# Will this change to a Trainium2 kernel pass its check?

The kernel runs 3 model parts in a row (starcoder3, gmlpb, pe) on the 8 cores of one Trainium2 chip. It is written with Tile and Bass and kept as a source tree under src/, which a build step joins into one file. The check builds it, runs it in the instruction-level simulator with the race detector on, and compares the outputs with a reference. The source before the change passes.

## The change

~~~diff
--- a/src/common/vectors.py
+++ b/src/common/vectors.py
@@ -17,8 +17,9 @@
         for name, source in names:
             self.at[name] = (page, self.used[page], len(blocks))
             for first, size in blocks:
-                row, at = rows[self.used[page] : self.used[page] + 1, 0:size], self.k.pid * own + first
-                dmas.append((row, self.k.ins[source][bass.ds(at, size)].unsqueeze(0)))
+                for col in range(0, 128, size):
+                    row = rows[self.used[page] : self.used[page] + 1, col : col + size]
+                    dmas.append((row, self.k.ins[source][bass.ds(self.k.pid * own + first, size)].unsqueeze(0)))
                 self.used[page] += 1
         assert self.used[page] <= 128
         return dmas
--- a/src/gmlpb/config.py
+++ b/src/gmlpb/config.py
@@ -4,4 +4,5 @@
 KT = WIDTH // P
 OWN = HALF // CORES
 BLOCKS = ((0, 128), (128, 64))
+WIDE = 256
 
--- a/src/gmlpb/features.py
+++ b/src/gmlpb/features.py
@@ -1,8 +1,7 @@
 from src.common.kern import ACT, OP
 from src.common.norm_rows import inverse_root
 from src.common.order import section
-from src.common.rows import by_tile, natural
-from src.gmlpb.config import BLOCKS, KT, OWN, P, TILES
+from src.gmlpb.config import BLOCKS, CORES, KT, OWN, P, TILES, WIDE
 def gates(k, b):
     m = k.mem
     with section(k, f"gm_gates{b}"):
@@ -27,14 +26,13 @@
 def values(k, b):
     m = k.mem
     with section(k, f"gm_values{b}"):
-        for i, (first, size) in enumerate(BLOCKS):
-            psum = k.bank(4 + i)[0:size, :]
+        for i in range(2):
+            psum = k.bank(4 + i)
             for kt in range(KT):
-                h = natural(m[f"gm_h{b}{kt // (KT // 2)}"][:, kt % (KT // 2), :, :], 0, TILES)
-                w = m[f"gm_wv{b}"][:, kt, first : first + size]
-                last = k.pe.matmul(by_tile(psum), w, h, start=kt == 0, stop=kt == KT - 1)
+                h = m[f"gm_h{b}{kt // (KT // 2)}"][:, kt % (KT // 2), :, :].rearrange("q c r -> q (c r)")
+                last = k.pe.matmul(psum, m[f"gm_wv{b}"][:, kt, P * i : P * i + P], h, start=kt == 0, stop=kt == KT - 1)
             k.ACT.wait(k.PE.mark(last))
-            out, bias = m[f"gm_u{i}"][:], k.vec(f"gm_bv{b}", i)[0:size]
+            out, bias = m[f"gm_u{i}"][:], k.vec(f"gm_bv{b}", i)
             k.over(k.ACT.mark(k.act.activation(out, psum, ACT.Gelu_apprx_tanh, bias=bias, scale=1.0)), 4 + i, f"gm_u{i}")
 def normalize(k, b):
     m, roots = k.mem, []
@@ -50,35 +48,37 @@
             for i in range(2):
                 t = 2 * half + i
                 args = mv[:, t, 0:1], mv[:, t, 1:2], OP.subtract, OP.mult
-                done = k.DVE.mark(k.dve.tensor_scalar(m[f"gm_n{half}"][:, i, :], m["gm_v"][:, t, :], *args))
+                for out, first in ((slice(0, OWN), 0), (slice(OWN, WIDE), BLOCKS[1][0])):
+                    done = k.DVE.mark(k.dve.tensor_scalar(m[f"gm_n{half}"][:, i, out], m["gm_v"][:, t, first:], *args))
             k.over(done, f"gm_n{half}")
 def mix(k, b):
     m = k.mem
     with section(k, f"gm_mix{b}"):
         for half in range(2):
-            for i, (first, size) in enumerate(BLOCKS):
-                psum = k.bank(4 + i)[0:size, :]
+            for i in range(2):
                 for j in range(2):
-                    n, w = m[f"gm_n{half}"][:, j, first : first + size], m[f"gm_wposT{b}"][:, 2 * half + j, :]
-                    last = k.pe.matmul(psum, n, w, start=half + j == 0, stop=half + j == 2)
+                    n, w = m[f"gm_n{half}"][:, j, P * i : P * i + P], m[f"gm_wposT{b}"][:, 2 * half + j, :]
+                    last = k.pe.matmul(k.bank(4 + i), n, w, start=half + j == 0, stop=half + j == 2)
                 if half:
-                    gate(k, b, i, size, psum, k.PE.mark(last))
-def gate(k, b, i, size, psum, ready):
+                    gate(k, b, i, k.PE.mark(last))
+def gate(k, b, i, ready):
     m = k.mem
     k.DVE.wait(ready)
-    z, c, gain = m[f"gm_z{i}"][:], m[f"gm_c{b}{i}"][:], k.vec(f"gm_gs{b}", i)[0:size]
-    k.over(k.DVE.mark(k.dve.scalar_tensor_tensor(z, psum, gain, c, OP.mult, OP.add)), 4 + i)
+    z, c, gain = m[f"gm_z{i}"][:], m[f"gm_c{b}{i}"][:], k.vec(f"gm_gs{b}", i)
+    k.over(k.DVE.mark(k.dve.scalar_tensor_tensor(z, k.bank(4 + i), gain, c, OP.mult, OP.add)), 4 + i)
     k.DVE.wait_own()
     k.over(k.DVE.mark(k.dve.tensor_tensor(z, z, m[f"gm_u{i}"][:], OP.mult)), f"gm_z{i}")
-def output(k, b):
+def send(k, b, meet):
+    m, pattern = k.mem, "R q (S f) -> S q R f"
+    meet.scatter(m[f"gm_zr{b}0"][:], m["gm_z0"][:], pattern)
+    half, received = BLOCKS[1][1], m[f"gm_zr{b}1"]
+    pairs = [(received[:half, 1:, :], m["gm_z1"][:half, :], None), (received[half:, :CORES, :], m["gm_z1"][half:, :], None)]
+    meet.exchanges(pairs, rearrange=pattern)
+def output(k, b, psum):
     m = k.mem
-    with section(k, f"gm_output{b}"):
-        for i in range(2):
-            for t in range(TILES):
-                z, w = m[f"gm_z{i}"][:, P * t : P * t + P], m[f"gm_wout{b}{i}"][:]
-                last = k.PE.mark(k.pe.matmul(k.bank(t), z, w, start=i == 0, stop=i == 1))
-                if i:
-                    line, copy = ((k.ACT, k.act.copy), (k.DVE, k.dve.tensor_copy))[t % 2]
-                    line.wait(last)
-                    k.over(line.mark(copy(m[f"gm_part{t}"][:], k.bank(t))), t, f"gm_part{t}")
+    pairs = [(m[f"gm_zr{b}0"][:, r, :], m[f"gm_wouta{b}"][:, r, :]) for r in range(CORES)]
+    pairs += [(m[f"gm_zr{b}1"][:, 2 * i + 1, :], m[f"gm_woutb{b}"][:, i, :]) for i in range(CORES // 2)]
+    for i, (z, w) in enumerate(pairs):
+        last = k.pe.matmul(psum, z, w, start=i == 0, stop=i == len(pairs) - 1)
+    return last
 
--- a/src/gmlpb/layer.py
+++ b/src/gmlpb/layer.py
@@ -13,11 +13,13 @@
         turn_vectors(k, 1, 5, scaled=[("pe_b_q", SCALE)])
 def weights(k):
     for b in range(2):
-        k.stream.send(loads.w_in(k, b) + loads.w_out(k, b) + [loads.positions(k, b)])
+        k.stream.send(loads.w_in(k, b) + [loads.positions(k, b)])
     k.stream.send(loads.late_biases(k))
+    for b in range(2):
+        k.stream.send(loads.w_out(k, b))
 def buffers(k, b):
     m = k.mem
-    return [m[f"gm_h{b}0"][:], m[f"gm_h{b}1"][:], m[f"gm_allstats{b}"][:]] + [m[f"gm_recv{b}{t}"][:] for t in range(TILES)]
+    return [m[f"gm_{name}"][:] for name in (f"h{b}0", f"h{b}1", f"allstats{b}", f"zr{b}0", f"zr{b}1")]
 def block(k, b, x, meet, late):
     m = k.mem
     rows.stats(k, b, x)
@@ -47,18 +49,16 @@
     warm(k, 2, f"mix{b}", bank=3)
     features.normalize(k, b)
     features.mix(k, b)
-    features.output(k, b)
-    pairs = [(m[f"gm_recv{b}{t}"][:], m[f"gm_part{t}"][:]) for t in range(TILES)]
-    for some in (pairs[:2], pairs[2:3], pairs[3:]):
-        meet.scatter_rows(*some)
+    features.send(k, b, meet)
     k.rest.fill(f"gm_parts{b}")
 def run(k):
     m = k.mem
     rows_ = lambda t: m["sc_y0" if t < TILES else "sc_y0_last"][16 * t : 16 * t + 16, :]
     low = Output(k, "y0_low", rows_, 512, k.outs[0][:, 0:512], range(TILES + 1))
     outs = buffers(k, 0) + buffers(k, 1) + k.rest.buffers(range(2)) + [low.all[:]]
-    with meeting(k, outs, n=len(outs) - 3) as meet:
+    with meeting(k, outs, n=len(outs) - 1, phases=2, roots=1) as meet:
         block(k, 0, lambda: m["sc_y0"][0:ROWS, :], meet, lambda: low.send(meet))
+        meet.phase_over()
         pe_layer.early_loads(k)
         rows.collect(k, 0, "gm_x")
         block(k, 1, lambda: m["gm_x"][:], meet, lambda: k.rest.send(meet, range(2)))
--- a/src/gmlpb/loads.py
+++ b/src/gmlpb/loads.py
@@ -1,5 +1,5 @@
 from concourse import bass
-from src.gmlpb.config import BLOCKS, HALF, OWN, P, ROWS
+from src.gmlpb.config import BLOCKS, HALF, OWN, P, ROWS, WIDE
 def vectors(k):
     pairs = []
     for b in range(2):
@@ -21,20 +21,22 @@
         row = k.ins[f"gmlpb_b_out{b}"][:].unsqueeze(0).to_broadcast([ROWS, 512])
         out.append((f"gm_bo{b}", [(k.mem[f"gm_bo{b}"][:], row)]))
         row = k.ins[f"gmlpb_b_pos{b}"].rearrange("p o -> o p").to_broadcast([P, 512])
-        out.append((f"gm_bp{b}", [(k.mem[f"gm_bp{b}"][:], row)]))
+        out.append((f"gm_bpos{b}", [(k.mem[f"gm_bpos{b}"][:], row)]))
     return out
 def positions(k, b):
     return f"gm_wpos{b}", [(k.mem[f"gm_wpos{b}"][:], k.ins[f"gmlpb_w_pos{b}"].rearrange("(t q) p -> q t p", q=P))]
 def w_in(k, b):
     w = k.ins[f"gmlpb_w_in{b}"].rearrange("(k p) f -> p k f", p=P)
-    loads = []
-    for name, first in (("wg", HALF), ("wv", 0)):
-        loads.append((f"gm_{name}{b}", [(k.mem[f"gm_{name}{b}"][:], w[:, :, bass.ds(k.pid * OWN + first, OWN)])]))
-    return loads
+    gates, values = k.mem[f"gm_wg{b}"], k.mem[f"gm_wv{b}"]
+    cols = lambda first, size: w[:, :, bass.ds(k.pid * OWN + first, size)]
+    first, size = BLOCKS[1]
+    twice = [(values[:, :, 0:OWN], cols(0, OWN)), (values[:, :, OWN:WIDE], cols(first, size))]
+    return [(f"gm_wg{b}", [(gates[:], cols(HALF, OWN))]), (f"gm_wv{b}", twice)]
 def w_out(k, b):
-    w = k.ins[f"gmlpb_w_out{b}"]
-    return [
-        (f"gm_wout{b}{i}", [(k.mem[f"gm_wout{b}{i}"][:], w[bass.ds(k.pid * OWN + first, size), :])])
-        for i, (first, size) in enumerate(BLOCKS)
-    ]
+    w, (first, size) = k.ins[f"gmlpb_w_out{b}"], BLOCKS[1]
+    one, two = k.mem[f"gm_wouta{b}"], k.mem[f"gm_woutb{b}"]
+    by_core = w.rearrange("(r f) n -> f r n", f=OWN)
+    by_pair = w.rearrange("(i h f) n -> h f i n", h=2, f=OWN)
+    halves = [(two[size * h : size * h + size], by_pair[h, first : first + size]) for h in range(2)]
+    return [(f"gm_wouta{b}", [(one[:], by_core[0:first])]), (f"gm_woutb{b}", halves)]
 
--- a/src/gmlpb/plan.py
+++ b/src/gmlpb/plan.py
@@ -1,5 +1,5 @@
 from src.common.kern import BF16, F32
-from src.gmlpb.config import KT, OWN, P, ROWS, TILES
+from src.gmlpb.config import CORES, KT, OWN, P, ROWS, TILES, WIDE
 from src.starcoder3.plan import RA, RB, RC, RD, SLOT
 def place(k, places):
     at, end = k.mem.place, places["end"]
@@ -7,13 +7,14 @@
         last = f"gm_{b}"
         slot, wide, small = RC + SLOT * b + 1024, RC + SLOT * (2 + b) + 1024, RC + SLOT * 4 + 1024
         at(f"gm_wg{b}", [128, KT, OWN], BF16, slot, ("sc_upA", last))
-        at(f"gm_wv{b}", [128, KT, OWN], BF16, slot + 1536, ("sc_upA", last))
-        at(f"gm_wout{b}0", [128, 512], BF16, slot + 3072, ("sc_upA", last))
-        at(f"gm_wout{b}1", [64, 512], BF16, slot + 4096, ("sc_upA", last))
+        at(f"gm_wv{b}", [128, KT, WIDE], BF16, slot + 1536, ("sc_upA", last))
+        at(f"gm_wouta{b}", [128, CORES, 512], BF16, RD + (10240, 27648)[b], ("gm_0", last))
+        at(f"gm_woutb{b}", [128, CORES // 2, 512], BF16, RD + (18432, 22528)[b], ("gm_0", last))
         at(f"gm_wposT{b}", [128, TILES, 512], BF16, wide, ("sc_upA", last))
-        at(f"gm_c{b}1", [64, 512], BF16, wide + 4096, ("sc_upA", last))
+        at(f"gm_c{b}1", [128, 512], BF16, wide + 4096, ("sc_upA", last))
         at(f"gm_c{b}0", [128, 512], BF16, small + 1024 * b, ("sc_upA", last))
         at(f"gm_wpos{b}", [128, TILES, 512], BF16, RB + SLOT * (3 + b) + 1024, ("sc_upA", "sc_upB"))
+        at(f"gm_bpos{b}", [P, 512], BF16, RB + SLOT * (3 + b) + 5120, ("sc_upA", "sc_upB"))
     for b in range(2):
         at(f"gm_bg{b}", [1, OWN], BF16, end + 1024 + 384 * b, ("start", "gm_1"))
         at(f"gm_bo{b}", [ROWS, 512], BF16, places["bias0"] + 1024 * b, ("sc_upA", "gm_1"))
@@ -22,24 +23,19 @@
     low, high = RA, RA + 12800
     for half in range(2):
         at(f"gm_h0{half}", [128, KT // 2, 8, ROWS], BF16, low + 2048 * half, ("gm_0", "gm_1"))
-        at(f"gm_h1{half}", [128, KT // 2, 8, ROWS], BF16, RD + 25600 + 2048 * half, ("gm_0", "gm_1"))
+        at(f"gm_h1{half}", [128, KT // 2, 8, ROWS], BF16, high + 7680 + 2048 * half, ("gm_0", "gm_1"))
         at(f"gm_h_own{half}", [128, KT // 2, ROWS], BF16, high + 3072 + 256 * half, ("gm_0", "gm_1"))
+        at(f"gm_n{half}", [128, 2, WIDE], BF16, low + 5632 + 1024 * half, ("gm_0", "gm_1"))
+        at(f"gm_u{half}", [128, 512], BF16, low + 7680 + 1024 * half, ("gm_0", "gm_1"))
+        at(f"gm_z{half}", [128, 512], BF16, low + 9728 + 1024 * half, ("gm_0", "gm_1"))
     at("gm_v", [128, TILES, OWN], BF16, low + 4096, ("gm_0", "gm_1"))
-    for half in range(2):
-        at(f"gm_n{half}", [128, 2, OWN], BF16, low + 5632 + 768 * half, ("gm_0", "gm_1"))
-    at("gm_u0", [128, 512], BF16, low + 7168, ("gm_0", "gm_1"))
-    at("gm_u1", [64, 512], BF16, low + 8192, ("gm_0", "gm_1"))
-    at("gm_z0", [128, 512], BF16, low + 9216, ("gm_0", "gm_1"))
-    at("gm_z1", [64, 512], BF16, low + 10240, ("gm_0", "gm_1"))
-    at("gm_stats", [128, TILES, 6], F32, low + 11264, ("gm_0", "gm_1"))
-    at("gm_allstats0", [128, 8, TILES, 6], F32, low + 11360, ("gm_0", "gm_1"))
-    at("gm_allstats1", [128, 8, TILES, 6], F32, RD + 33792, ("gm_0", "gm_1"))
+    at("gm_stats", [128, TILES, 6], F32, low + 11776, ("gm_0", "gm_1"))
+    for b in range(2):
+        at(f"gm_allstats{b}", [128, 8, TILES, 6], F32, (low + 11872, high + 3584)[b], ("gm_0", "gm_1"))
+        at(f"gm_zr{b}0", [128, CORES, ROWS], BF16, high + 4608 + 1024 * b, ("gm_0", "gm_1"))
+        at(f"gm_zr{b}1", [128, CORES + 1, ROWS], BF16, high + (11776, 13824)[b], ("gm_0", "gm_1"))
     at("gm_x", [ROWS, 512], F32, high, ("gm_0", "gm_1"))
     at("gm_rows_n", [ROWS, 512], BF16, high + 2048, ("gm_0", "gm_1"))
-    for t in range(TILES):
-        at(f"gm_part{t}", [128, 512], BF16, high + 3584 + 1024 * t, ("gm_0", "gm_1"))
-        at(f"gm_recv0{t}", [128, 512], BF16, high + 7680 + 1024 * t, ("gm_0", "gm_1"))
-        at(f"gm_recv1{t}", [128, 512], BF16, RD + 29696 + 1024 * t, ("gm_0", "gm_1"))
     at("gm_y", [ROWS, 512], BF16, high + 16384, ("gm_1", "end"))
     at("turn_temp", [128, KT * ROWS], F32, high + 17408, ("gm_0", "end"))
 
--- a/src/gmlpb/positions.py
+++ b/src/gmlpb/positions.py
@@ -1,14 +1,14 @@
 from src.common.flip import flip
 from src.common.kern import OP
 from src.common.order import Ring, section
-from src.gmlpb.config import BLOCKS, P, TILES
+from src.gmlpb.config import P, TILES
 def permute(k, b):
     m = k.mem
     with section(k, f"gm_permute{b}"):
-        for q in range(TILES):
-            out = m[f"gm_wperm{b}"][:, q, :].rearrange("q (c t p) -> q c t p", t=TILES, p=16)
-            raw = m[f"gm_wpos{b}"][:, q, :].rearrange("q (t c p) -> q c t p", t=TILES, p=16)
-            k.POOL.mark(k.pool.tensor_copy(out, raw))
+        pairs = [(m[f"gm_wperm{b}"][:, q, :], m[f"gm_wpos{b}"][:, q, :]) for q in range(TILES)]
+        for out, raw in (*pairs, (m[f"gm_bp{b}"][:], m[f"gm_bpos{b}"][:])):
+            out = out.rearrange("q (c t p) -> q c t p", t=TILES, p=16)
+            k.POOL.mark(k.pool.tensor_copy(out, raw.rearrange("q (t c p) -> q c t p", t=TILES, p=16)))
 def transpose(k, b, half):
     m = k.mem
     with section(k, f"gm_transpose{b}{half}"):
@@ -19,7 +19,8 @@
             view, turned = flip(k, bank, blocks, m["ident"][:], P)
             line, copy = lines[i]
             line.wait(turned)
-            banks.free(line.mark(copy(m[f"gm_wposT{b}"][:, :, P * q : P * q + P], view)))
+            out = m[f"gm_wposT{b}"][:].rearrange("k n (c t p) -> k n t c p", t=TILES, p=16)[:, :, q]
+            banks.free(line.mark(copy(out, view.rearrange("k n (c p) -> k n c p", p=16))))
         banks.over(k)
 def constants(k, b):
     m = k.mem
@@ -28,10 +29,9 @@
         for t in range(TILES):
             last = k.pe.matmul(sums, m["ones"][:], m[f"gm_wposT{b}"][:, t, :], start=t == 0, stop=t == TILES - 1)
         k.DVE.wait(k.PE.mark(last))
-        for i, (first, size) in enumerate(BLOCKS):
-            bias, c = k.vec(f"gm_bs{b}", i)[0:size], m[f"gm_c{b}{i}"]
-            args = sums[0:size, :], bias, m[f"gm_bp{b}"][0:size, :], OP.mult, OP.add
-            last = k.DVE.mark(k.dve.scalar_tensor_tensor(c[:], *args))
+        for i in range(2):
+            bias, c = k.vec(f"gm_bs{b}", i), m[f"gm_c{b}{i}"]
+            last = k.DVE.mark(k.dve.scalar_tensor_tensor(c[:], sums, bias, m[f"gm_bp{b}"][:], OP.mult, OP.add))
             k.over(last, f"gm_c{b}{i}")
         k.over(last, 4)
 
--- a/src/gmlpb/rows.py
+++ b/src/gmlpb/rows.py
@@ -1,10 +1,9 @@
-from src.common.collect import add_parts
 from src.common.flip import turn_rows
 from src.common.kern import OP
 from src.common.norm_rows import center_scale, row_stats
 from src.common.order import Ring, section
-from src.common.setup import idle
-from src.gmlpb.config import KT, ROWS, TILES
+from src.gmlpb import features
+from src.gmlpb.config import KT, ROWS
 def stats(k, b, x):
     with section(k, f"gm_rowstats{b}"):
         small = k.mem["small"]
@@ -26,9 +25,7 @@
 def collect(k, b, out):
     m = k.mem
     with section(k, f"gm_collect{b}"):
-        spare, received = Ring([1]), [m[f"gm_recv{b}{t}"][:] for t in range(TILES)]
-        psum, summed = add_parts(k, 0, received, ROWS, [], lambda i: i > 1 and idle(k, 1, spare))
-        spare.over(k)
-        k.DVE.wait(summed)
+        psum = k.bank(0)[0:ROWS, :]
+        k.DVE.wait(k.PE.mark(features.output(k, b, psum)))
         k.over(k.DVE.mark(k.dve.tensor_tensor(m[out][:], m["gm_x"][:], psum, OP.add)), out, 0)
 
--- a/src/schedule.py
+++ b/src/schedule.py
@@ -17,7 +17,7 @@
     with k.tc.manual_schedule():
         program(k)
 GAPS = {"low0": 1, "low1": 1, "gm_norm": 2, "gm_h": 3, "gm_stats00": 1, "gm_stats01": 1, "gm_stats1": 2}
-GAPS |= {"gm_parts0": 3, "gm_parts1": 2, "pe_norm": 2, "pe_h": 2}
+GAPS |= {"gm_parts0": 2, "gm_parts1": 2, "pe_norm": 2, "pe_h": 3}
 def program(k):
     k.rest = Rest(k, GAPS)
     setup.identity(k)
--- a/src/starcoder3/plan.py
+++ b/src/starcoder3/plan.py
@@ -31,7 +31,7 @@
         at(f"sc_low_part{t}", [128, 512], BF16, RB + SLOT * t, ("sc_upB", "gm_0"))
         at(f"sc_low_recv{t}", [128, 512], BF16, RC + SLOT * t, ("sc_upA", "gm_0"))
         at(f"sc_high_part{t}", [128, 512 * (COLS - 1)], BF16, RB + SLOT * t + 1024, ("gm_0", "gm_1" if t < 2 else "pe_in"))
-        at(f"sc_high_recv{t}", [128, 512 * (COLS - 1)], BF16, RD + 5120 * t, ("gm_0", "end"))
+        at(f"sc_high_recv{t}", [128, 512 * (COLS - 1)], BF16, RD + 5120 * t, ("gm_0" if t < 2 else "pe_in", "end"))
     at("sc_affine", [128, 4, KT], F32, places["end"] + 2560, ("start", "sc_upA"))
     at("vec_rows1", [128, 128], BF16, places["end"] + 2944, ("start", "sc_upA"))
     at("sc_affine_raw", [4 * PIECES, P * PIECE], BF16, RC + 4 * SLOT + 1280, ("start", "sc_ln1"))
~~~

## Review

The change moves the output exchange of the gmlpb blocks from row parts to a scatter of z and adds phases to the meeting. Where are meeting, scatter, exchanges, phase_over and Output defined or called in src?

~~~text
$ grep -rnE 'meeting|def scatter|exchanges|phase_over|scatter_rows|class Meet|class Rest|class Output|\.scatter\(|\.gather\(|def all_gather' src
src/starcoder3/down.py:16:        meet.scatter_rows(*some)
src/starcoder3/layer.py:2:from src.common.exchange import meeting
src/starcoder3/layer.py:28:    with meeting(k, outs, phases=1) as meet:
src/starcoder3/layer.py:52:    with meeting(k, outs) as meet:
src/starcoder3/layer.py:107:    with meeting(k, [m[f"sc_low_recv{t}"][:] for t in range(TILES)]) as meet:
src/starcoder3/kv.py:34:    meet.scatter(m["sc_k_raw"][:], m["sc_k_dup"][:].rearrange("q s t -> q (s t)"), "R q (S t) -> S q R t")
src/starcoder3/kv.py:35:    meet.scatter(m["sc_v"][:], own, "R t p (S f) -> S (R p) t f", source=m["sc_v_dup"][:])
src/starcoder3/rest.py:8:class Rest:
src/starcoder3/attend.py:62:        meet.scatter_rows((k.mem[f"sc_recv{t}"][:], k.mem[f"sc_part{t}"][:]))
src/pe/layer.py:1:from src.common.exchange import meeting
src/pe/layer.py:17:        meet.scatter_rows((k.mem[f"pe_recv{t}{j}"][:], k.mem[f"pe_part{t}{j}"][:]))
src/pe/layer.py:31:    with meeting(k, outs + k.rest.buffers(range(2, 5)), n=n, phases=2, roots=len(roots)) as meet:
src/pe/layer.py:66:        meet.phase_over()
src/common/root.py:2:class Output:
src/common/exchange.py:5:class Meeting:
src/common/exchange.py:27:        self.exchanges([(out, mine, source)], **pattern)
src/common/exchange.py:28:    def exchanges(self, triples, **pattern):
src/common/exchange.py:35:    def phase_over(self):
src/common/exchange.py:42:    def scatter(self, out, mine, pattern, source=None):
src/common/exchange.py:45:        self.gather(all_.rearrange("q c b t -> q c (b t)"), own[:].rearrange("q b t -> q (b t)"), "R q f -> S q R f")
src/common/exchange.py:46:    def scatter_rows(self, *pairs):
src/common/exchange.py:47:        self.exchanges([(received, parts, None) for received, parts in pairs], rearrange="R (S p) f -> S (R p) f")
src/common/exchange.py:49:def meeting(k, outs, stream=None, n=None, phases=0, roots=0):
src/common/exchange.py:54:        assert one.turn == n and not one.root_locals, "a semaphore of the meeting is not used"
src/common/exchange.py:55:        one.phase_over()
src/gmlpb/layer.py:1:from src.common.exchange import meeting
src/gmlpb/layer.py:27:        meet.gather(m[f"gm_h{b}{half}"][:], m[f"gm_h_own{half}"][:], "R q b t -> S q b R t")
src/gmlpb/layer.py:33:    meet.gather(all_.rearrange("p c t s -> p c (t s)"), stats, "R p f -> S p R f")
src/gmlpb/layer.py:53:        meet.scatter_rows(*some)
src/gmlpb/layer.py:60:    with meeting(k, outs, n=len(outs) - 3) as meet:
~~~

The grep put the meeting in src/common/exchange.py and its gmlpb use at src/gmlpb/layer.py line 60. How does the meeting count turns, phases and roots?

~~~text
$ cat -n src/common/exchange.py | sed -n '1,70p'
1	from contextlib import contextmanager
2	from concourse import bass, mybir
3	from concourse.libnrt import PhysicalAddress, get_dma_mask_from_physical, logical_to_physical_core_id
4	from src.common.kern import CORES, EVERYONE
5	class Meeting:
6	    def __init__(self, k, cc, n, phases, roots):
7	        self.k, self.cc, self.turn, self.sources = k, cc, 0, []
8	        self.locals, self.root_locals = list(cc.sems[n : n + phases]), list(cc.sems[n + phases : n + phases + roots])
9	        self.local = self.locals.pop(0) if phases else None
10	    def to_root(self, out, pieces):
11	        sem, local = self.cc.sems[self.turn], self.root_locals.pop(0) if self.root_locals else None
12	        self.turn += 1
13	        for arm in self.k.tc.SwitchCoreId([mybir.EngineType.Pool]):
14	            rank = arm.logical % CORES
15	            places = [logical_to_physical_core_id(arm.logical - rank + r, arm.node_id_4) for r in range(CORES)]
16	            root = PhysicalAddress.from_phys(places[0], node_id=arm.node_id_4)
17	            masks = [get_dma_mask_from_physical(place, places[0]) for place in places]
18	            moves = []
19	            for piece, rows in pieces:
20	                moves.append(([bass.Src(rows)], [bass.Dst(piece(rank), rid=root.rid, pnc=root.pnc, write_sem=sem.sem)]))
21	            self.cc.remote_dma_fused([bass.RemoteDMATransfer(dma_engine_mask=masks[rank], pieces=moves)], local_sem=local)
22	            if local:
23	                self.cc.wait_inc(local, bin(masks[rank]).count("1"), acquire_for_writing=[rows for _, rows in pieces])
24	            if rank == 0:
25	                self.cc.wait_inc(sem, sum(bin(mask).count("1") for mask in masks), acquire=[out])
26	    def exchange(self, out, mine, source=None, **pattern):
27	        self.exchanges([(out, mine, source)], **pattern)
28	    def exchanges(self, triples, **pattern):
29	        sem, total = self.cc.sems[self.turn], 0
30	        self.turn += 1
31	        for out, mine, source in triples:
32	            total += self.cc.remote_dma_broadcast_einops(out, mine, remote_sem=sem, local_sem=self.local, **pattern)
33	            self.sources.append(mine if source is None else source)
34	        self.cc.wait_inc(sem, total, acquire=[out for out, _, _ in triples])
35	    def phase_over(self):
36	        if self.local and self.sources:
37	            n = len(self.sources) * self.k.nc.gpsimd.remote_dma_broadcast_local_sem_inc
38	            self.cc.wait_inc(self.local, n, acquire_for_writing=self.sources)
39	        self.local, self.sources = self.locals.pop(0) if self.locals else None, []
40	    def gather(self, out, mine, pattern):
41	        self.exchange(out, mine, repeat=pattern)
42	    def scatter(self, out, mine, pattern, source=None):
43	        self.exchange(out, mine, source, rearrange=pattern)
44	    def gather_turned(self, all_, own):
45	        self.gather(all_.rearrange("q c b t -> q c (b t)"), own[:].rearrange("q b t -> q (b t)"), "R q f -> S q R f")
46	    def scatter_rows(self, *pairs):
47	        self.exchanges([(received, parts, None) for received, parts in pairs], rearrange="R (S p) f -> S (R p) f")
48	@contextmanager
49	def meeting(k, outs, stream=None, n=None, phases=0, roots=0):
50	    n = n or len(outs)
51	    with k.tc.collective(replica_groups=EVERYONE, shared_outs=outs, sems=n + phases + roots, stream=stream) as cc:
52	        one = Meeting(k, cc, n, phases, roots)
53	        yield one
54	        assert one.turn == n and not one.root_locals, "a semaphore of the meeting is not used"
55	        one.phase_over()
~~~

Each exchange takes one semaphore per turn and line 54 asserts that turn equals n; phase_over hands the phase's local count and its sources to cc.wait_inc at line 38 and then rotates to the next local semaphore. Which exchanges does src/gmlpb/layer.py make per block and in which order?

~~~text
$ cat -n src/gmlpb/layer.py | sed -n '1,75p'
1	from src.common.exchange import meeting
2	from src.common.order import section
3	from src.common.root import Output
4	from src.common.setup import turn_vectors, warm
5	from src.gmlpb import features, loads, positions, rows
6	from src.gmlpb.config import ROWS, TILES
7	from src.pe import enter
8	from src.pe import layer as pe_layer
9	from src.pe.config import SCALE
10	from src.starcoder3 import down
11	def vectors(k):
12	    with section(k, "gm_vectors"):
13	        turn_vectors(k, 1, 5, scaled=[("pe_b_q", SCALE)])
14	def weights(k):
15	    for b in range(2):
16	        k.stream.send(loads.w_in(k, b) + loads.w_out(k, b) + [loads.positions(k, b)])
17	    k.stream.send(loads.late_biases(k))
18	def buffers(k, b):
19	    m = k.mem
20	    return [m[f"gm_h{b}0"][:], m[f"gm_h{b}1"][:], m[f"gm_allstats{b}"][:]] + [m[f"gm_recv{b}{t}"][:] for t in range(TILES)]
21	def block(k, b, x, meet, late):
22	    m = k.mem
23	    rows.stats(k, b, x)
24	    k.rest.fill("gm_norm")
25	    rows.turn(k, b, x)
26	    for half in range(2):
27	        meet.gather(m[f"gm_h{b}{half}"][:], m[f"gm_h_own{half}"][:], "R q b t -> S q b R t")
28	    rows.add_bias(k, b, x)
29	    positions.constants(k, b)
30	    k.rest.fill("gm_h")
31	    features.gates(k, b)
32	    stats, all_ = m["gm_stats"][:].rearrange("p t s -> p (t s)"), m[f"gm_allstats{b}"][:]
33	    meet.gather(all_.rearrange("p c t s -> p c (t s)"), stats, "R p f -> S p R f")
34	    if b:
35	        late()
36	    features.values(k, b)
37	    if b == 0:
38	        down.last_low_rows(k, 3)
39	        late()
40	    if b:
41	        enter.tables(k)
42	        k.rest.fill("gm_stats1")
43	    else:
44	        for half in range(2):
45	            positions.transpose(k, 1, half)
46	            k.rest.fill(f"gm_stats0{half}")
47	    warm(k, 2, f"mix{b}", bank=3)
48	    features.normalize(k, b)
49	    features.mix(k, b)
50	    features.output(k, b)
51	    pairs = [(m[f"gm_recv{b}{t}"][:], m[f"gm_part{t}"][:]) for t in range(TILES)]
52	    for some in (pairs[:2], pairs[2:3], pairs[3:]):
53	        meet.scatter_rows(*some)
54	    k.rest.fill(f"gm_parts{b}")
55	def run(k):
56	    m = k.mem
57	    rows_ = lambda t: m["sc_y0" if t < TILES else "sc_y0_last"][16 * t : 16 * t + 16, :]
58	    low = Output(k, "y0_low", rows_, 512, k.outs[0][:, 0:512], range(TILES + 1))
59	    outs = buffers(k, 0) + buffers(k, 1) + k.rest.buffers(range(2)) + [low.all[:]]
60	    with meeting(k, outs, n=len(outs) - 3) as meet:
61	        block(k, 0, lambda: m["sc_y0"][0:ROWS, :], meet, lambda: low.send(meet))
62	        pe_layer.early_loads(k)
63	        rows.collect(k, 0, "gm_x")
64	        block(k, 1, lambda: m["gm_x"][:], meet, lambda: k.rest.send(meet, range(2)))
65	    return low
~~~

The meeting also serves the Rest buffers: what does Rest add to the gmlpb meeting?

~~~text
$ cat -n src/starcoder3/rest.py | sed -n '1,75p'
1	from src.common.arena import BANKS
2	from src.common.order import Ring, section
3	from src.common.parts import Parts
4	from src.common.root import Output
5	from src.starcoder3 import down
6	from src.starcoder3.config import A, B, COLS, TILES
7	PIECES = COLS - 1
8	class Rest:
9	    def __init__(self, k, gaps):
10	        self.k, self.gaps, self.made, self.sent, self.summed, self.turn = k, gaps, 0, 0, 0, 0
11	    def fill(self, gap):
12	        k, groups = self.k, range(self.made, min(self.made + self.gaps[gap], PIECES * TILES))
13	        if not groups:
14	            return
15	        self.turn += 1
16	        with section(k, f"sc_rest{self.turn}"):
17	            parts = Parts(k, Ring(BANKS["rest"]), ("act",))
18	            for g in groups:
19	                down.group(k, parts, g // PIECES, 1 + g % PIECES)
20	            parts.banks.over(k)
21	        self.made = groups.stop
22	    def buffers(self, tiles):
23	        return [self.k.mem[f"sc_high_recv{t}"][:] for t in tiles]
24	    def send(self, meet, tiles):
25	        assert tiles.stop * PIECES <= self.made
26	        down.send(self.k, meet, "high", tiles)
27	        self.sent = tiles.stop
28	    def sums(self, n):
29	        k, steps = self.k, range(self.summed, self.summed + n)
30	        assert self.sent >= (A.n if steps.stop <= PIECES else TILES)
31	        with section(k, f"sc_sums{self.summed}"):
32	            banks = Ring(BANKS["rest"])
33	            for i in steps:
34	                down.high_rows(k, (A, B)[i // PIECES], 1 + i % PIECES, banks)
35	            banks.over(k)
36	        self.summed = steps.stop
37	    def pieces(self, n):
38	        steps = range(self.summed, self.summed + n)
39	        self.summed = steps.stop
40	        return [lambda banks, i=i: down.high_rows(self.k, (A, B)[i // PIECES], 1 + i % PIECES, banks) for i in steps]
41	    def output(self, tiles):
42	        k = self.k
43	        chunk = A if tiles.start < B.first else B
44	        def rows(t):
45	            first = 16 * (t - chunk.first)
46	            return k.mem[f"sc_x1{chunk.name}"][first : first + 16, 512:]
47	        out = k.outs[0][128 * tiles.start : 128 * tiles.stop, 512:]
48	        return Output(k, f"y0_high{tiles.start}", rows, 512 * PIECES, out, tiles)
~~~

Turns: two blocks of three gathers plus two exchanges give 10, low.send 1 and rest.send likely 1, against n = 5 + 5 + 2 + 1 - 1 = 12. How does the arena check lives and overlaps?

~~~text
$ cat -n src/common/arena.py | sed -n '1,60p'
1	import math
2	from concourse import mybir
3	from src.stages import WHEN
4	SLAB = 207 * 1024
5	BANKS = {
6	    "scores": (0, 1),
7	    "turned": (2, 3),
8	    "mixed": 4,
9	    "beside": (5, 6, 7),
10	    "first_norm": (0, 1, 2, 3),
11	    "queries": (2, 3, 4, 5, 6, 7),
12	    "turn_a": (1, 2, 3),
13	    "hidden": (0, 1, 2, 3, 4, 5),
14	    "sums_b": (6, 7),
15	    "turn_b": (0, 1, 6, 7),
16	    "low": (4, 5, 6),
17	    "rest": (6, 7),
18	}
19	class Placed:
20	    def __init__(self, name, handle, touch):
21	        self.name, self.handle, self.touch, self.shape = name, handle, touch, handle.shape
22	    def __getitem__(self, key):
23	        self.touch(self.name, self.handle)
24	        return self.handle[key]
25	class Arena:
26	    def __init__(self, nc, touch):
27	        self.nc, self.touch = nc, touch
28	        self.base = -(-nc.sbuf_base // 32) * 32
29	        nc.alloc_sbuf_tensor("arena", [128, SLAB], mybir.dt.uint8)
30	        self.placed, self.tensors = [], {}
31	    def place(self, name, shape, dtype, offset, life):
32	        size, life = math.prod(shape[1:]) * mybir.dt.size(dtype), (WHEN[life[0]], WHEN[life[1]])
33	        assert offset % 32 == 0 and offset + size <= SLAB, (name, offset, size)
34	        for other, at, length, lives in self.placed:
35	            apart = at + length <= offset or offset + size <= at or lives[1] < life[0] or life[1] < lives[0]
36	            assert apart, f"{name} {offset, size, life} meets {other} {at, length, lives}"
37	        self.placed.append((name, offset, size, life))
38	        handle = self.nc.alloc_sbuf_tensor_at(name, list(shape), dtype, offset=self.base + offset)
39	        self.tensors[name] = Placed(name, handle, self.touch)
40	    def __getitem__(self, name):
41	        return self.tensors[name]
~~~

The arena refuses placed tiles whose bytes and inclusive stage lives overlap. The change moves sc_high_recv tiles of t from 2 on to the phase pe_in. Where do RA, RB, RC, RD and SLOT start, and which starcoder3 tiles lie in them until when?

~~~text
$ cat -n src/starcoder3/plan.py | sed -n '1,70p'
1	from src.common.kern import BF16, F32
2	from src.starcoder3.config import A, B, CHUNKS, COLS, HEADS, KT, P, PIECE, PIECES, ROWS, TILES, TOKENS, UP_BLOCKS, WIDTH
3	SLOT = 6144
4	RA, RB, RC, RD, RE, RF, S = 0, 31232, 61952, 92672, 129536, 147968, 166400
5	def place(k, s):
6	    at = k.mem.place
7	    weights(at)
8	    first_norm(at)
9	    for i, c in enumerate(CHUNKS):
10	        at(f"sc_x1{c.name}", [c.rows, WIDTH], BF16, s + 6144 * i, ("start", "end"))
11	    s += 12288
12	    at("sc_bias_kv", [4, P], BF16, s, ("start", "sc_kv"))
13	    places = {"bias0": s, "att": s + 4096, "mix": s + 16640, "h2own": s + 20480, "end": s + 24320}
14	    attention(at, places)
15	    for g in range(PIECES):
16	        at(f"sc_h2A_own{g}", [128, PIECE, A.rows], BF16, places["bias0"] + 2048 + 384 * g, ("sc_collectA", "sc_upA"))
17	        own = (places["h2own"] + 2560, places["end"] + 3200)[g // 2] + 576 * (g % 2)
18	        at(f"sc_h2B_own{g}", [128, PIECE, B.rows], BF16, own, ("sc_collectA", "sc_upA"))
19	        at(f"sc_h2A{g}", [128, 8, PIECE, A.rows], BF16, RA + 3200 * g, ("sc_collectA", "sc_upA"))
20	        at(f"sc_h2B{g}", [128, 8, PIECE, B.rows], BF16, RA + 12800 + 4608 * g, ("sc_collectA", "sc_upB"))
21	        at(f"sc_n2A{g}", [A.rows, P * PIECE], BF16, RB + 1536 * g, ("sc_collectA", "sc_collectA"))
22	        at(f"sc_n2B{g}", [B.rows, P * PIECE], BF16, RB + SLOT + 1536 * g, ("sc_collectA", "sc_upA"))
23	    at("sc_temp2", [128, PIECE * B.rows], F32, places["att"] + 11392, ("sc_collectA", "sc_upA"))
24	    for b in range(UP_BLOCKS):
25	        at(f"sc_hidA{b}", [128, 256], BF16, places["att"] + 512 * b, ("sc_upA", "gm_1"))
26	        at(f"sc_hidB{b}", [128, 384], BF16, places["att"] + 3072 + 768 * b, ("sc_upA", "pe_in"))
27	    for t in range(TILES):
28	        part = ("sc_collectA" if t == 4 else "sc_att", "sc_att" if t < 2 else "sc_collectA")
29	        at(f"sc_part{t}", [128, WIDTH], BF16, RB + SLOT * t, part)
30	        at(f"sc_recv{t}", [128, WIDTH], BF16, RC + SLOT * t, ("sc_att", "sc_collectA"))
31	        at(f"sc_low_part{t}", [128, 512], BF16, RB + SLOT * t, ("sc_upB", "gm_0"))
32	        at(f"sc_low_recv{t}", [128, 512], BF16, RC + SLOT * t, ("sc_upA", "gm_0"))
33	        at(f"sc_high_part{t}", [128, 512 * (COLS - 1)], BF16, RB + SLOT * t + 1024, ("gm_0", "gm_1" if t < 2 else "pe_in"))
34	        at(f"sc_high_recv{t}", [128, 512 * (COLS - 1)], BF16, RD + 5120 * t, ("gm_0", "end"))
35	    at("sc_affine", [128, 4, KT], F32, places["end"] + 2560, ("start", "sc_upA"))
36	    at("vec_rows1", [128, 128], BF16, places["end"] + 2944, ("start", "sc_upA"))
37	    at("sc_affine_raw", [4 * PIECES, P * PIECE], BF16, RC + 4 * SLOT + 1280, ("start", "sc_ln1"))
38	    at("sc_y0", [16 * (TILES - 1), 512], BF16, places["end"], ("gm_0", "end"))
39	    at("sc_y0_last", [ROWS, 512], BF16, places["mix"] + 2560, ("gm_0", "gm_1"))
40	    return places
41	def weights(at):
42	    for g in range(4):
43	        at(f"sc_wk{g}", [128, 6, 256], BF16, RB + SLOT * g, ("start", "sc_kv"))
44	        at(f"sc_wv{g}", [128, 6, 256], BF16, RB + SLOT * g + 3072, ("start", "sc_kv"))
45	        at(f"sc_wq{g}", [128, 6, 384], BF16, RE + 4608 * g, ("start", "sc_q"))
46	        at(f"sc_wup{g}", [128, 6, 768], BF16, RD + 9216 * g, ("start", "sc_upB"))
47	    for h in range(HEADS):
48	        at(f"sc_wo{h}", [128, WIDTH], BF16, RF + SLOT * h, ("start", "sc_collectA"))
49	    for b in range(UP_BLOCKS):
50	        base, first = (RE, "sc_att") if b < 3 else (RF, "sc_upA")
51	        at(f"sc_wdown{b}", [128, WIDTH], BF16, base + SLOT * (b % 3), (first, "gm_1"))
52	def first_norm(at):
53	    at("sc_x_0", [ROWS, WIDTH // 2], BF16, RC, ("start", "sc_ln1"))
54	    at("sc_x_1", [ROWS, WIDTH // 2], BF16, RB + 4 * SLOT, ("start", "sc_ln1"))
55	    at("sc_temp1", [128, PIECE * B.rows], F32, RC + 4 * SLOT + 3072, ("start", "sc_ln1"))
56	    at("sc_n", [ROWS, WIDTH], BF16, RC + SLOT, ("start", "sc_ln1"))
57	    own = RC + 2 * SLOT
58	    for g in range(PIECES):
59	        at(f"sc_h1A_own{g}", [128, PIECE, A.rows], BF16, own + 384 * g, ("start", "sc_kv"))
60	        at(f"sc_h1B_own{g}", [128, PIECE, B.rows], BF16, own + 1536 + 576 * g, ("start", "sc_kv"))
61	        at(f"sc_h1A{g}", [128, 8, PIECE, A.rows], BF16, RA + 3200 * g, ("start", "sc_q"))
62	        at(f"sc_h1B{g}", [128, 8, PIECE, B.rows], BF16, RA + 12800 + 4608 * g, ("start", "sc_att"))
63	    at("sc_v_own", [128, 2, ROWS], BF16, RC + 2 * SLOT + 3840, ("start", "sc_kv"))
64	    at("sc_k_dup", [128, 8, ROWS], BF16, RC + 2 * SLOT + 4352, ("start", "sc_kv"))
65	    at("sc_v_dup", [ROWS, 8, 128], BF16, RC + 3 * SLOT, ("start", "sc_kv"))
66	    at("sc_rot_raw", [128, 2, TILES, 64], BF16, RC + 3 * SLOT + 2048, ("start", "sc_ln1"))
67	    at("vec_rows0", [128, 128], BF16, RC + 3 * SLOT + 4608, ("start", "sc_q"))
68	def attention(at, places):
69	    s = places["att"]
70	    at("sc_q", [128, HEADS, TOKENS], BF16, s, ("sc_q", "sc_att"))
~~~

The sc_wup regions bind RD until sc_upB. What do the docs say of overlapping tensors?

~~~text
$ grep -rnE 'shared_outs|release=|overlap.*tensor|alloc_sbuf_tensor_at|garbage|another tensor' docs
(library or docs, not printed)
~~~

The docs search pointed to docs/trainium-docs/programming-models/02-tile.md, where line 154 is on the order of aliases. What do lines 152 to 184 say on the order of aliases?

~~~text
$ cat -n docs/trainium-docs/programming-models/02-tile.md | sed -n '152,184p'
(library or docs, not printed)
~~~

How do the starcoder mlp and the permute, transpose and weight calls follow one another from line 80 of src/starcoder3/layer.py?

~~~text
$ cat -n src/starcoder3/layer.py | sed -n '80,140p'
80	            up.blocks(k, A, range(g, g + 1))
81	        sum_b(k)
82	        up.blocks(k, A, range(2, PIECES), range(2, 4))
83	        residual.turn_and_send(k, B, meet, BANKS["turn_b"], lambda g: g > 1 or up.block(k, A, 4 + g, range(2, PIECES)))
84	        residual.add_bias(k, B, "b_down")
85	    k.stream.hold(["sc_recv4"])
86	    k.stream.send([loads.w_down(k, b) for b in range(1, UP_BLOCKS)])
87	    k.stream.hold([f"sc_h2B{PIECES - 1}"])
88	    gm_layer.weights(k)
89	def sum_b(k):
90	    with section(k, "sc_sumB"):
91	        sums = Ring(BANKS["sums_b"])
92	        for j in range(COLS):
93	            residual.collect_piece(k, B, j, sums)
94	            if j in (2, 4):
95	                up.block(k, A, j // 2 - 1, range(2, PIECES))
96	        sums.over(k)
97	    residual.norm(k, B)
98	def low_columns(k, tiles, meet):
99	    with section(k, f"sc_low{tiles[0]}"):
100	        parts = Parts(k, Ring(BANKS["low"]))
101	        for t in tiles:
102	            down.group(k, parts, t, 0)
103	        parts.banks.over(k)
104	    down.send(k, meet, "low", tiles)
105	def mlp(k):
106	    m = k.mem
107	    with meeting(k, [m[f"sc_low_recv{t}"][:] for t in range(TILES)]) as meet:
108	        low_columns(k, A.tiles, meet)
109	        for b in range(2):
110	            gm_positions.permute(k, b)
111	        for g in range(PIECES):
112	            up.blocks(k, B, range(g, g + 1))
113	        low_columns(k, range(B.first, TILES - 1), meet)
114	        gm_positions.transpose(k, 0, 0)
115	        k.rest.fill("low0")
116	        low_columns(k, range(TILES - 1, TILES), meet)
117	        gm_positions.transpose(k, 0, 1)
118	        k.rest.fill("low1")
119	    with section(k, "sc_low"):
120	        k.over(down.low_rows(k, 3), 3, "sc_y0")
~~~

By line 154 of that page, tensors that alloc_sbuf_tensor_at put on common bytes under different names are aliases where no handle was built by hand, and for a critical section with done= Tile orders their accesses outside its body and at its edges as if they overlapped in a single tensor. In src/starcoder3/layer.py gm_layer.weights stands at line 88, ahead of up.blocks for B at line 112; the change sends w_out there, gm_wouta0 into RD+10240..18432 over sc_wup1 at RD+9216..18432. Which lines read sc_wup, and for which g?

~~~text
$ grep -rnE 'sc_wup|def block|range\(PIECES\)|gm_weights|\.weights\(k\)|w_out\(k' src
src/starcoder3/config.py:23:def block(rows, j):
src/starcoder3/layer.py:27:    outs = [m[f"sc_h1{c.name}{g}"][:] for c in CHUNKS for g in range(PIECES)] + [m["sc_k_raw"][:], m["sc_v"][:]]
src/starcoder3/layer.py:50:    outs = [m[f"sc_recv{t}"][:] for t in range(TILES)] + [m[f"sc_h2{c.name}{g}"][:] for c in CHUNKS for g in range(PIECES)]
src/starcoder3/layer.py:88:    gm_layer.weights(k)
src/starcoder3/layer.py:111:        for g in range(PIECES):
src/starcoder3/plan.py:15:    for g in range(PIECES):
src/starcoder3/plan.py:46:        at(f"sc_wup{g}", [128, 6, 768], BF16, RD + 9216 * g, ("start", "sc_upB"))
src/starcoder3/plan.py:58:    for g in range(PIECES):
src/starcoder3/up.py:6:def block(k, chunk, b, pieces):
src/starcoder3/up.py:12:            w = m[f"sc_wup{g}"][:, i, P * b : P * b + P]
src/starcoder3/up.py:20:def blocks(k, chunk, pieces, which=range(UP_BLOCKS)):
src/starcoder3/loads.py:30:    return whole(k, f"sc_wup{g}", piece(k.ins["starcoder3_w_up"], g))
src/starcoder3/ln1.py:15:        for g in range(PIECES):
src/starcoder3/ln1.py:19:        for g in range(PIECES):
src/starcoder3/ln1.py:45:    for g in range(PIECES):
src/starcoder3/residual.py:27:    for g in range(PIECES):
src/gmlpb/layer.py:16:        k.stream.send(loads.w_in(k, b) + loads.w_out(k, b) + [loads.positions(k, b)])
src/gmlpb/layer.py:21:def block(k, b, x, meet, late):
src/gmlpb/loads.py:34:def w_out(k, b):
~~~

src/starcoder3/up.py line 12 reads sc_wup for each g, run for B from mlp, after the w_out sends in program order. Which simulator or check code in lib/concourse speaks of ownership, a foreign tensor or a mismatched writer of SBUF bytes?

~~~text
$ grep -rnE '(reads? .{0,60}(overwritten|other tensor|another tensor|different tensor|not written|initialized)|owner of (the )?bytes|(uninit|unwritten).{0,40}(read|sbuf|SBUF|memory))' lib/concourse
(library or docs, not printed)
~~~

Do lines 1 to 25 of src/starcoder3/up.py read whole pieces of sc_wup in the products for chunk B?

~~~text
$ cat -n src/starcoder3/up.py | sed -n '1,30p'
1	from src.common.arena import BANKS
2	from src.common.kern import ACT
3	from src.common.order import section
4	from src.common.rows import by_tile, natural
5	from src.starcoder3.config import KT, P, PIECE, UP_BLOCKS
6	def block(k, chunk, b, pieces):
7	    m, bank = k.mem, BANKS["hidden"][b]
8	    psum = k.bank(bank)[:, 0 : chunk.size]
9	    for g in pieces:
10	        for i in range(PIECE):
11	            kt, moving = PIECE * g + i, natural(m[f"sc_h2{chunk.name}{g}"][:, :, i, :], 0, chunk.n)
12	            w = m[f"sc_wup{g}"][:, i, P * b : P * b + P]
13	            product = k.pe.matmul(by_tile(psum), w, moving, start=kt == 0, stop=kt == KT - 1)
14	    product = k.PE.mark(product)
15	    if kt == KT - 1:
16	        k.ACT.wait(product)
17	        hid = m[f"sc_hid{chunk.name}{b}"][:]
18	        done = k.ACT.mark(k.act.activation(hid, psum, ACT.Gelu_apprx_tanh, bias=k.vec("sc_b_up", b), scale=1.0))
19	        k.over(done, bank, f"sc_hid{chunk.name}{b}")
20	def blocks(k, chunk, pieces, which=range(UP_BLOCKS)):
21	    with section(k, f"sc_up{chunk.name}{pieces.start}{which.start}"):
22	        for b in which:
23	            block(k, chunk, b, pieces)
~~~

bass_interp_rust.pyi lines 453 to 465 make a read of another tensor's bytes raise by default, and src/starcoder3/up.py lines 9 to 13 read each piece given of sc_wup. What does the check report for the products of chunk B behind the loads of gm_wouta0?

## Verdict

1. The change moves the w_out loads to RD and sends them at the end of gm_layer.weights. Before, gm_wout lay in RC.
2. src/starcoder3/layer.py calls gm_layer.weights at line 88, ahead of up.blocks for chunk B at lines 111-112. gm_wouta0 covers RD+10240..18432, inside sc_wup1 at RD+9216..18432. up.py line 12 reads sc_wup for chunk B. The arena compares stage names (gm_0 after sc_upB), so it accepts the placement.
3. Tile orders these two aliases at the edges of the section that sends the load: the load waits for earlier readers, and the later matmuls of B wait for the load. They read bytes of gm_wouta0. The simulator's check for reads of another tensor's bytes (bass_interp_rust.pyi lines 453-465) likely raises. This risk weighs most. It is ordered, so a race is unlikely.
4. Turns: 10 + 1 + 1 = 12 = n, closed by exchange.py line 54. Local increments per exchange were not read; open.
5. Columns: z1's two halves match by_pair in w_out (slot 2i+1 holds core 2i below, 2i+1 above); the position order c t p agrees in gm_wposT and gm_bp. Closed by the diff.

Forecast: bad read.

## The check

~~~text
tile_stack_starcoder3_gmlpb_pe.py: 50 modules, 2012 lines
E   concourse.bass_interp.WorkerFailure: Worker process crashed during simulation: 1 (exit code 1), 2 (exit code 1), 3 (exit code 1), 4 (exit code 1), 5 (exit code 1), 6 (exit code 1), 7 (exit code 1), 8 (exit code 1)
E   Worker 1 raised RuntimeError: Attempt to read data for sbuf tensor timed_kernel/sc_wup1_122 (id: 33) accessed memory that's potentially conflicting with
E     - timed_kernel/gm_wouta0_262 (debug: Some(OpDebugInfo(OpDebugInfoData { op_name: None, tensorizer_id: None, filename: Some("tile_stack_starcoder3_gmlpb_pe.py"), lineno: Some(45), bass_funcname: Some("common_arena__Arena.place"), kernel_name: Some("test_tile_stack_starcoder3_gmlpb_pe:timed_kernel"), 
E    [len(self.mem_ids) = 275]
E   caused by RuntimeError: in instruction I-2445: OpDebugInfo(OpDebugInfoData { op_name: None, tensorizer_id: None, filename: Some("tile_stack_starcoder3_gmlpb_pe.py"), lineno: Some(117), bass_funcname: Some("common_kern__Engine.__getattr__.<locals>.call"), kernel_name: Some("test_tile_stack_starcoder3_gmlpb_pe:timed_kernel"), 
E   (The other workers' errors are in this exception's `raised`, and on stderr.)
1 failed
~~~

## Finding the cause

The run raised on sc_wup1 against gm_wouta0, as the load sent ahead of the B products would bring about. Which stream sends of src stand between the call of weights and the B products?

~~~text
$ grep -rnE 'stream\.(send|hold)|w_out|def weights|gm_layer\.|up\.blocks\(k, B' src
src/starcoder3/layer.py:17:    k.stream.send(loads.rows(k))
src/starcoder3/layer.py:18:    k.side_stream.send([loads.affine(k)])
src/starcoder3/layer.py:19:    k.stream.send([load for g in range(4) for load in loads.w_kv(k, g)], max_dma_last_dim=1536)
src/starcoder3/layer.py:20:    k.stream.send([loads.w_q(k, g) for g in range(4)], max_dma_last_dim=2304)
src/starcoder3/layer.py:24:    k.stream.send([(name, dmas)] + gm_loads.biases(k))
src/starcoder3/layer.py:33:        k.side_stream.send([loads.bias_kv(k), loads.vectors(k), loads.rotation(k)])
src/starcoder3/layer.py:41:    k.stream.hold([f"sc_h1B{PIECES - 1}"])
src/starcoder3/layer.py:42:    k.stream.send([loads.w_o(k, h) for h in range(3)] + loads.residual(k))
src/starcoder3/layer.py:43:    k.stream.send([loads.w_up(k, g) for g in range(2)])
src/starcoder3/layer.py:57:        k.stream.hold(["sc_recv1"])
src/starcoder3/layer.py:58:        k.stream.send([loads.w_up(k, g) for g in range(2, 4)] + [loads.w_down(k, 0)])
src/starcoder3/layer.py:77:        gm_layer.vectors(k)
src/starcoder3/layer.py:85:    k.stream.hold(["sc_recv4"])
src/starcoder3/layer.py:86:    k.stream.send([loads.w_down(k, b) for b in range(1, UP_BLOCKS)])
src/starcoder3/layer.py:87:    k.stream.hold([f"sc_h2B{PIECES - 1}"])
src/starcoder3/layer.py:88:    gm_layer.weights(k)
src/starcoder3/layer.py:112:            up.blocks(k, B, range(g, g + 1))
src/starcoder3/plan.py:41:def weights(at):
src/pe/layer.py:11:    k.stream.send([loads.tables(k), loads.w_qkv(k), loads.weights(k, "o")])
src/pe/layer.py:13:    k.stream.send([loads.repeated(k, "pe_scales", ("ls_a", "ls_m")), loads.repeated(k, "pe_bias", ("b_o", "b_down"))])
src/pe/layer.py:14:    k.stream.send([loads.weights(k, "down"), loads.weights(k, "up")])
src/pe/loads.py:14:def weights(k, name):
src/schedule.py:28:    low = gm_layer.run(k)
src/gmlpb/layer.py:14:def weights(k):
src/gmlpb/layer.py:16:        k.stream.send(loads.w_in(k, b) + [loads.positions(k, b)])
src/gmlpb/layer.py:17:    k.stream.send(loads.late_biases(k))
src/gmlpb/layer.py:19:        k.stream.send(loads.w_out(k, b))
src/gmlpb/loads.py:35:def w_out(k, b):
src/gmlpb/loads.py:36:    w, (first, size) = k.ins[f"gmlpb_w_out{b}"], BLOCKS[1]
~~~

Which tensor do the read errors of check.log name, and on which instruction?

~~~text
$ grep -rnE 'Attempt to read|^.{0,6}- timed_kernel|in instruction I-' check.log
18:RuntimeError: in instruction I-2445: OpDebugInfo(OpDebugInfoData { op_name: None, tensorizer_id: None, filename: Some("tile_stack_starcoder3_gmlpb_pe.py"), lineno: Some(117), bass_funcname: Some("common_kern__Engine.__getattr__.<locals>.call"), kernel_name: Some("test_tile_stack_st
34:RuntimeError: Attempt to read data for sbuf tensor timed_kernel/sc_wup1_122 (id: 33) accessed memory that's potentially conflicting with
38:RuntimeError: in instruction I-2445: OpDebugInfo(OpDebugInfoData { op_name: None, tensorizer_id: None, filename: Some("tile_stack_starcoder3_gmlpb_pe.py"), lineno: Some(117), bass_funcname: Some("common_kern__Engine.__getattr__.<locals>.call"), kernel_name: Some("test_tile_stack_st
54:RuntimeError: Attempt to read data for sbuf tensor timed_kernel/sc_wup1_122 (id: 33) accessed memory that's potentially conflicting with
58:RuntimeError: in instruction I-2445: OpDebugInfo(OpDebugInfoData { op_name: None, tensorizer_id: None, filename: Some("tile_stack_starcoder3_gmlpb_pe.py"), lineno: Some(117), bass_funcname: Some("common_kern__Engine.__getattr__.<locals>.call"), kernel_name: Some("test_tile_stack_st
74:RuntimeError: Attempt to read data for sbuf tensor timed_kernel/sc_wup1_122 (id: 33) accessed memory that's potentially conflicting with
78:RuntimeError: in instruction I-2445: OpDebugInfo(OpDebugInfoData { op_name: None, tensorizer_id: None, filename: Some("tile_stack_starcoder3_gmlpb_pe.py"), lineno: Some(117), bass_funcname: Some("common_kern__Engine.__getattr__.<locals>.call"), kernel_name: Some("test_tile_stack_st
94:RuntimeError: Attempt to read data for sbuf tensor timed_kernel/sc_wup1_122 (id: 33) accessed memory that's potentially conflicting with
98:RuntimeError: in instruction I-2445: OpDebugInfo(OpDebugInfoData { op_name: None, tensorizer_id: None, filename: Some("tile_stack_starcoder3_gmlpb_pe.py"), lineno: Some(117), bass_funcname: Some("common_kern__Engine.__getattr__.<locals>.call"), kernel_name: Some("test_tile_stack_st
114:RuntimeError: Attempt to read data for sbuf tensor timed_kernel/sc_wup1_122 (id: 33) accessed memory that's potentially conflicting with
118:RuntimeError: in instruction I-2445: OpDebugInfo(OpDebugInfoData { op_name: None, tensorizer_id: None, filename: Some("tile_stack_starcoder3_gmlpb_pe.py"), lineno: Some(117), bass_funcname: Some("common_kern__Engine.__getattr__.<locals>.call"), kernel_name: Some("test_tile_stack_s
134:RuntimeError: Attempt to read data for sbuf tensor timed_kernel/sc_wup1_122 (id: 33) accessed memory that's potentially conflicting with
[cut]
~~~

Each printed read error of the log names sc_wup1, and each printed instruction is I-2445; the check's output names gm_wouta0 as the other tensor for worker 1; the listing puts weights at line 88 and the B products at line 112 of src/starcoder3/layer.py, with no stream send of that file behind line 88. Does sending w_out after line 112 cure the reads of sc_wup?

The message names a read through sc_wup1 that finds bytes written through gm_wouta0. The changed plan puts gm_wouta0 at RD+10240..18432, inside sc_wup1 at RD+9216..18432. The added lines 18 and 19 of src/gmlpb/layer.py send w_out at the end of weights, which src/starcoder3/layer.py calls at line 88. The matmuls for chunk B, line 13 of src/starcoder3/up.py, come later in program order, from line 112. Tile orders these two aliases at the edges of the section that sends the load, so the load waits for the products of chunk A but not for those of chunk B, which then read w_out. The arena compares stage names, sc_upB before gm_0, and cannot see where the load is sent. The sends have to come after line 112.

~~~diff
--- a/src/gmlpb/layer.py
+++ b/src/gmlpb/layer.py
@@ -15,6 +15,7 @@
     for b in range(2):
         k.stream.send(loads.w_in(k, b) + [loads.positions(k, b)])
     k.stream.send(loads.late_biases(k))
+def late_weights(k):
     for b in range(2):
         k.stream.send(loads.w_out(k, b))
 def buffers(k, b):
--- a/src/starcoder3/layer.py
+++ b/src/starcoder3/layer.py
@@ -110,6 +110,7 @@
             gm_positions.permute(k, b)
         for g in range(PIECES):
             up.blocks(k, B, range(g, g + 1))
+        gm_layer.late_weights(k)
         low_columns(k, range(B.first, TILES - 1), meet)
         gm_positions.transpose(k, 0, 0)
         k.rest.fill("low0")
~~~

The reads of sc_wup likely find their own bytes, and the kernel likely builds and passes. The part that stays open is the pe meeting, whose pe_recv00 and sc_high_recv4 share bytes with gm_zr10 and gm_woutb1, read by the collect inside that meeting.

~~~text
tile_stack_starcoder3_gmlpb_pe.py: 50 modules, 2014 lines
E   concourse.bass_interp.WorkerRaceCondition: Worker process crashed during simulation: 1 (exit code 1), 3 (exit code 1), 4 (exit code 1), 5 (exit code 1), 6 (exit code 1), 7 (exit code 1), 8 (exit code 1)
E   Worker 1 raised bass_rust.RaceCondition: Multi-core race on timed_kernel/sc_high_recv4_254: prior op issued by core 0, current op issued by core 1 (detected on core 0)
E   WRITE(timed_kernel/sc_high_recv4_254) without proper synchronization with prior op READ(timed_kernel/gm_woutb1_272) which is core 0 PE instruction #1315, but this WRITE is only synchronized with core 0 PE instructions through #1294.
E   Prior Instruction I-4437 :  PE Matmult wait:S[collective_1_88]>=80 out=[dt.float32@bank0_set:[[512, 64], [1, 512]]] in=[dt.bfloat16@timed_kernel/gm_woutb1_272_set:[[2048, 128], [1, 512]], dt.bfloat16@timed_kernel/gm_zr11_305_set+64:[[576, 128], [1, 64]]] start_tensor_calc=False stop_tensor_calc=False tile_size=(128, 64) tile_position=(0, 0)  layer=timed_kernel
E   Current Instruction I-5745 :  PL RemoteDMABroadcastHostgenTriggerAnt wait:S[act_line]>=124 out=[dt.bfloat16@timed_kernel/sc_high_recv4_254_set:[[2560, 128], [1, 2560]]] in=[dt.bfloat16@timed_kernel/sc_high_part4_253_set:[[2560, 128], [1, 2560]]] contiguous_bytes=5120 remote_sem=128 remote_sem_name=collective_9_88 local_sem_update=SyncUpdate(sync_type='semaphore', id=149, ant_name='collective_30_88', update_mode='sem-add-imm', update_value=16, update_reg=None) src_stride_d=4194304 src_stride_i=262144 src_stride_j=0 dst_stride_s=4194304 dst_stride_i=262144 dst_stride_j=0 dim_i=16 dim_j=1 dst_shared=False cce=0 cce_dtype=0 replica_group_size=8 port_peer_only=False  layer=timed_kernel
E   Prior READ AP: PhysicalAccessPattern(ap=[[2048, 128], [1, 512]], offset=0, dtype=dt.bfloat16, dynamic_ap_info=None, memref='timed_kernel/gm_woutb1_272', memsetref='timed_kernel/gm_woutb1_272_set', shape_register=None, bass_ap=None)
E   Current WRITE AP: PhysicalAccessPattern(ap=[[2560, 16], [1, 2560]], offset=40960, dtype=dt.bfloat16, dynamic_ap_info=None, memref='timed_kernel/sc_high_recv4_254', memsetref='timed_kernel/sc_high_recv4_254_set', shape_register=None, bass_ap=None)
E   Shadow view of prior READ:1900
E   Shadow view of current WRITE:1951
E   Prior Instruction Traceback:
E     File "test_sim_stack_starcoder3_gmlpb_pe.py", line 1161, in test_tile_stack_starcoder3_gmlpb_pe
E       _rtest()
E     File "test_sim_stack_starcoder3_gmlpb_pe.py", line 867, in test_tile_stack_starcoder3_gmlpb_pe
E       _ret = tile_stack_starcoder3_gmlpb_pe_kernel(tc, ins, outs)
E     File "src/main.py:7, in tile_stack_starcoder3_gmlpb_pe_kernel
E       schedule__run(common_kern__Kern(tc, ins, outs))
E     File "src/schedule.py:18, in schedule__run
E       schedule__program(k)
E     File "src/schedule.py:29, in schedule__program
E       pe_layer__run(k, [low])
E     File "src/pe/layer.py:32, in pe_layer__run
E       gmlpb_rows__collect(k, 1, "gm_y")
E     File "src/gmlpb/rows.py:29, in gmlpb_rows__collect
E       k.DVE.wait(k.PE.mark(gmlpb_features__output(k, b, psum)))
E     File "src/gmlpb/features.py:82, in gmlpb_features__output
E       last = k.pe.matmul(psum, z, w, start=i == 0, stop=i == len(pairs) - 1)
E     File "src/common/kern.py:18, in call
E       return method(*args, **kwargs)
E   Current Instruction Traceback:
E     File "test_sim_stack_starcoder3_gmlpb_pe.py", line 1161, in test_tile_stack_starcoder3_gmlpb_pe
E       _rtest()
E     File "test_sim_stack_starcoder3_gmlpb_pe.py", line 867, in test_tile_stack_starcoder3_gmlpb_pe
E       _ret = tile_stack_starcoder3_gmlpb_pe_kernel(tc, ins, outs)
E     File "src/main.py:7, in tile_stack_starcoder3_gmlpb_pe_kernel
E       schedule__run(common_kern__Kern(tc, ins, outs))
E     File "src/schedule.py:18, in schedule__run
E       schedule__program(k)
E     File "src/schedule.py:29, in schedule__program
E       pe_layer__run(k, [low])
E     File "src/pe/layer.py:46, in pe_layer__run
...
E       trigger = self.tc.nc.gpsimd.remote_dma_broadcast_einops(
E     File "concourse/bass.py", line 830, in remote_dma_broadcast_einops
E   (The other workers' errors are in this exception's `raised`, and on stderr.)
1 failed
~~~

The run no longer names sc_wup1; it names the hazard left open, a write to sc_high_recv4 by core 1 unordered with the read of gm_woutb1 in collect(k, 1) on core 0. The remote write waits on act_line in the output. Does a hold of the pool queue on pe_h1 ahead of that send order the two?

The race is between gm_woutb1, read by the PE of core 0 in rows.collect(k, 1), src/pe/layer.py line 32, and the send of sc_high_recv4 by core 1, line 46. The bytes are RD+22528..26624 and RD+20480..25600, so they share 3072. The meeting's entry signal at line 31 comes before the collect and does not cover it. The printed wait of the sender is act_line, its own core; nothing received from core 0 after the collect stands before it. The change's plan put gm_woutb1 there; sc_high_recv for t from 2 on, moved to pe_in, passed the arena. pe_h1 of each core is sent after the norm of gm_y, which needs the collect, so its arrival from all cores, awaited by the pool before line 46, is the missing order.

~~~diff
--- a/src/pe/layer.py
+++ b/src/pe/layer.py
@@ -43,6 +43,7 @@
             one.write()
         qkv.run(k)
         table(k, ACT.Exp)
+        k.sends.hold(["pe_h1"])
         k.rest.send(meet, range(4, 5))
         high[0].send(meet)
         attend.run(k, k.rest.pieces(3))
~~~

The write to sc_high_recv4 likely follows the arrivals of pe_h1 on the sending core and so the reads of gm_woutb1 on each core, and the race should be gone. The kernel likely passes; pe_recv00 over gm_zr10 is sent later, behind the same hold.

~~~text
tile_stack_starcoder3_gmlpb_pe.py: 50 modules, 2015 lines
Relative error of output 0 in the simulator: 5.286e-03
Relative error of output 1 in the simulator: 7.751e-03
Relative error of output 2 in the simulator: 8.249e-03
1 passed
~~~

The fix was run again with one part left out at a time (lines of the changed kernel):
- src/gmlpb/layer.py:18: needed; without it: 
- src/pe/layer.py:46: needed; without it: E   concourse.bass_interp.WorkerRaceCondition: Worker process crashed during simulation: 1 (exit code 1), 2 (exit code 1), 3 (exit code 1), 4 (exit code 1), 5 (exit code 1), 6 (exit code 1), 7 (exit c
- src/starcoder3/layer.py:113: needed; without it: E   concourse.bass_interp.WorkerFailure: Worker process crashed during simulation: 5 (exit code 1), 8 (exit code 1)

## Why

The change places gm_wouta0 at RD+10240, inside sc_wup1, but sends its load from weights, called at line 88 of src/starcoder3/layer.py, ahead of the chunk B products that read sc_wup1. The first run stopped on a read of sc_wup1 conflicting with gm_wouta0. With the loads behind those products, the second run raised RaceCondition: core 1 wrote sc_high_recv4 unordered with core 0's read of gm_woutb1 in the collect at line 32 of src/pe/layer.py.

The first try slipped by ordering only the w_out loads; the send of sc_high_recv4 stayed unordered with that read. With a hold of k.sends on pe_h1 before that send the check passed, and without it WorkerRaceCondition returned.

The arena accepted both shared placements; what failed was a new tile's write not placed behind the old tile's last reads, and what held was that order.

Read before the verdict: src/common/exchange.py:1-70, src/gmlpb/layer.py:1-75, src/starcoder3/rest.py:1-75, src/common/arena.py:1-60, src/starcoder3/plan.py:1-70, docs/trainium-docs/programming-models/02-tile.md:152-184, src/starcoder3/layer.py:80-140, src/starcoder3/up.py:1-30.
